# Will this change to a Trainium2 kernel pass its check?

The kernel runs 4 model parts in a row (deberta, fastc, griffin, zamba) on the 8 cores of one Trainium2 chip. It is written with Tile and Bass and kept as a source tree under src/, which a build step joins into one file. The check builds it, runs it in the instruction-level simulator with the race detector on, and compares the outputs with a reference. The source before the change passes.

## The change

~~~diff
--- a/src/common/kit.py
+++ b/src/common/kit.py
@@ -2,6 +2,7 @@
 from src.common.exchange import Window
 BF, F32 = mybir.dt.bfloat16, mybir.dt.float32
 AF, ALU = mybir.ActivationFunctionType, mybir.AluOpType
+ROOT = AF.Abs_reciprocal_sqrt
 ds = bass.ds
 class Kit:
     def __init__(self, tc, ins, outs):
--- a/src/common/norms.py
+++ b/src/common/norms.py
@@ -1,16 +1,19 @@
 from src.common import warm
 from src.common.arena import Span
-from src.common.kit import AF, ALU, F32
+from src.common.kit import AF, ALU, F32, ROOT
 CHUNK = 256
 WARM_BANK, WARM = 3, 9
 def spans(first, last):
     return [Span("ln_stats", 24 * 3, first, last, copies=2), Span("ln_mv", 8, first, last, copies=2), Span("ln_rstd", 4, first, last, copies=2)]
-def rstd_of(k, var, n, eps, scale=1.0):
+def rstd_of(k, var, n, eps, scale=1.0, on_act=True):
     nc, r = k.nc, k.sb("ln_rstd", [128, 1], F32)
-    nc.vector.tensor_scalar(out=r[:n], in0=var, scalar1=scale, scalar2=eps, op0=ALU.mult, op1=ALU.add)
-    nc.gpsimd.tensor_tensor(out=r[:n], in0=r[:n], in1=k["neghalf"][:n], op=ALU.pow)
+    if on_act:
+        nc.scalar.activation(out=r[:n], in_=var, func=ROOT, bias=k[f"eps{eps}"][:n], scale=scale)
+    else:
+        nc.vector.tensor_scalar(out=r[:n], in0=var, scalar1=scale, scalar2=eps, op0=ALU.mult, op1=ALU.add)
+        nc.gpsimd.tensor_tensor(out=r[:n], in0=r[:n], in1=k["neghalf"][:n], op=ALU.pow)
     return r[:n]
-def layer_stats(k, x, eps, parts=(), add=None, dummies=WARM, jobs=0):
+def layer_stats(k, x, eps, parts=(), add=None, dummies=WARM, jobs=0, on_act=True):
     k.idle(jobs, True)
     warm.keep(k, WARM_BANK, dummies)
     n, width = x.shape
@@ -22,7 +25,7 @@
         for at in range(lo, hi, CHUNK):
             k.nc.vector.bn_stats(out=st[:n, at // CHUNK, :], in_=x[:, at : at + CHUNK])
     k.nc.vector.bn_aggr(out=mv[:n], in_=st[:n].rearrange("p a b -> p (a b)"))
-    return mv[:n, 0:1], rstd_of(k, mv[:n, 1:2], n, eps)
+    return mv[:n, 0:1], rstd_of(k, mv[:n, 1:2], n, eps, on_act=on_act)
 def normalize(k, out, x, mean, rstd):
     k.nc.vector.tensor_scalar(out=out, in0=x, scalar1=mean, scalar2=rstd, op0=ALU.subtract, op1=ALU.mult)
 def affine(k, out, between, x, mean, rstd, gain, bias):
--- a/src/common/rms.py
+++ b/src/common/rms.py
@@ -1,6 +1,5 @@
 from src.common.arena import Span
-from src.common.kit import AF, ALU, BF, F32
-ROOT = AF.Abs_reciprocal_sqrt
+from src.common.kit import AF, ALU, BF, F32, ROOT
 def spans(prefix, n, first, last, factors=1, wide=1, sums=1):
     return [Span(f"{prefix}_sq", 2 * n * wide, first, last, copies=2), Span(f"{prefix}_ss", 4 * n, first, last, copies=sums),
             Span(f"{prefix}_rms", 4 * n // 128, first, last, copies=sums), Span(f"{prefix}_rb", 4 * n, first, last, copies=factors)]
--- a/src/deberta/mlp.py
+++ b/src/deberta/mlp.py
@@ -1,5 +1,5 @@
 from src.common import norms
-from src.common.kit import AF, F32
+from src.common.kit import AF, F32, ROOT
 from src.common.matmul import pieces
 from src.common.mlp import CHUNK, Block, feed_forward
 from src.deberta.config import D, EPS, KD, KF, NEXT, OWN
@@ -10,8 +10,7 @@
     def up(kt, c):
         return k.stream.get(f"d_up{c // 2}")[:, kt, c % 2 * CHUNK : (c % 2 + 1) * CHUNK]
     block = Block("d_up", up, [k.stream.get(f"d_up{i}") for i in range(3)], lambda m: k.stream.get(f"d_down{m // 8}")[:, m % 8, :], KD, KF, AF.Gelu_apprx_tanh, k["d_bups"], (k["d_ba"], k["d_bdown"]))
-    feed_forward(k, block, parts, hT, hid, (2, 3, 6), (4, 5), between)
-    k.table(AF.Silu)
+    feed_forward(k, block, parts, hT, hid, (2, 3, 6), (4, 5), lambda: (k.table(ROOT), between()))
     k.stream.advance("d.end")
     y, n, y0 = k.sb("d_y2", [OWN, D], F32), k.sb("d_n2", [OWN, D], F32), k.sb("y0", [OWN, D])
     meanwhile()
--- a/src/deberta/output.py
+++ b/src/deberta/output.py
@@ -1,6 +1,6 @@
 from src.common import norms
 from src.common.arena import Banks
-from src.common.kit import ALU, F32, ds
+from src.common.kit import AF, ALU, F32, ds
 from src.common.matmul import narrow, pieces
 from src.deberta.config import D, EPS, KD, OWN
 def run(k):
@@ -18,5 +18,6 @@
     hT = k.sb("d_hT", [128, KD, OWN])
     cols = k["d_cols_"]
     norms.turn_affine(k, Banks(k, [4, 5]), n[:], hT, lambda i: cols.at("ga", i), lambda i: cols.at("ba", i))
+    k.table(AF.Gelu_apprx_tanh)
     nc.vector.tensor_tensor(out=k.sb("d_x1", [OWN, D], F32)[:], in0=n[:], in1=k["d_ga"][:], op=ALU.mult)
 
--- a/src/fastc/attention.py
+++ b/src/fastc/attention.py
@@ -26,9 +26,6 @@
         nc.gpsimd.tensor_copy(out=out[(slice(None), *dst)], in_=out[(slice(None), *src)])
     k.window.post("mix", out[:].rearrange("p s t -> p (s t)"), rearrange="R (a b) (S t) -> S (R b) a t", sizes={"b": RUN})
     k.stream.advance("f.out", k["f_mixr"][0:1, 0, 0:16])
-    nc.gpsimd.tensor_copy(out=k.sb("tick", [1, 16])[:], in_=k["f_mixr"][0:1, 0, 0:16])
-    k.window.deliver(k["y0"][:])
-    k.stream.start_aside("g_yu")
     k.table(AF.Sigmoid)
     warm.keep(k, 3, 14)
 
--- a/src/fastc/conv.py
+++ b/src/fastc/conv.py
@@ -6,7 +6,9 @@
 def gated(k):
     nc, cols, w = k.nc, k["f_cols_"], k.stream.get("f_pw1")
     n, hT = k.sb("f_n", [WIN, D]), k.sb("f_hT", [128, KD, WIN])
-    mean, rstd = norms.layer_stats(k, k["f_x2"][:], EPS, dummies=11)
+    mean, rstd = norms.layer_stats(k, k["f_x2"][:], EPS, dummies=11, on_act=False)
+    k.window.deliver(k["y0"][:])
+    k.stream.start_aside("g_yu")
     norms.normalize(k, n[:], k["f_x2"][:], mean, rstd)
     norms.turn_affine(k, Banks(k, [4, 5]), n[:], hT, lambda f: cols.at("g_c", f), lambda f: cols.at("b_c", f), order=k["f_perm"][:])
     sig, uT = k.sb("f_sig", [128, KD, WIN], F32), k.sb("f_uT", [128, KD, WIN])
@@ -27,12 +29,11 @@
 def run(k):
     nc, cols = k.nc, k["f_cols_"]
     uT = gated(k)
-    k.stream.start_aside("g_ri")
     ps = k.ps(0, [128, D], F32)
     for f in range(KD):
         accumulate(nc, ps[:OWN, f * 128 : (f + 1) * 128], [(uT[:, f, j : j + OWN], k["f_diag"][:, j, f, :]) for j in range(TAPS)])
     n, sT = k.sb("f_n", [OWN, D]), k.sb("f_sT", [128, KD, OWN])
-    mean, rstd = norms.layer_stats(k, ps[:OWN], EPS)
+    mean, rstd = norms.layer_stats(k, ps[:OWN], EPS, on_act=False)
     banks = Banks(k, [4, 5])
     for lo in range(0, KD, 2):
         def silu(_, turned, lo=lo):
--- a/src/fastc/ffn.py
+++ b/src/fastc/ffn.py
@@ -4,14 +4,14 @@
 from src.common.matmul import pieces
 from src.common.mlp import CHUNK, Block, feed_forward
 from src.fastc.config import D, EPS, KD, KF, OWN
-def block(k, i, x, row, out, between, meanwhile=None, jobs=0, dummies=0):
+def block(k, i, x, row, out, between, meanwhile, jobs=0, dummies=0, on_act=True):
     nc, cols = k.nc, k["f_cols_"]
     n, hT, hid = k.sb("f_n", [OWN, D]), k.sb("f_hT", [128, KD, OWN]), k.sb(f"f_hid{i}", [128, KF, OWN])
-    mean, rstd = norms.layer_stats(k, x, EPS, dummies=dummies, jobs=jobs)
+    mean, rstd = norms.layer_stats(k, x, EPS, dummies=dummies, jobs=jobs, on_act=on_act)
     norms.normalize(k, n[:], x, mean, rstd)
     norms.turn_affine(k, Banks(k, [4, 5]), n[:], hT, lambda f: cols.at(f"g_f{i}", f), lambda f: cols.at(f"b_f{i}", f))
-    if meanwhile:
-        meanwhile()
+    k.table(AF.Silu)
+    meanwhile()
     parts = pieces(k, (0,), OWN, D)
     def up(kt, c):
         return k.stream.get(f"f_up{i}{c // 2}")[:, kt, c % 2 * CHUNK : (c % 2 + 1) * CHUNK]
@@ -21,5 +21,5 @@
 def first(k, between, meanwhile):
     block(k, 1, k["y0"][:, :D], k["f_bf1"], k.sb("f_x1", [128, D], F32)[:OWN], between, meanwhile, dummies=4)
 def second(k, between):
-    block(k, 2, k["f_x3"][:], k["f_bf2"], k.sb("f_x4", [OWN, D], F32)[:], between, jobs=4)
+    block(k, 2, k["f_x3"][:], k["f_bf2"], k.sb("f_x4", [OWN, D], F32)[:], between, lambda: k.stream.start_aside("g_ri"), jobs=4, on_act=False)
 
--- a/src/fastc/qkv.py
+++ b/src/fastc/qkv.py
@@ -1,6 +1,6 @@
 from src.common import norms, warm
 from src.common.arena import Banks
-from src.common.kit import ALU, F32, ds
+from src.common.kit import AF, ALU, F32, ds
 from src.common.matmul import accumulate
 from src.common.softmax import Job
 from src.common.stream import Bundle
@@ -51,6 +51,7 @@
     return Job(0, groups, out=[("act", lambda: k.nc.scalar.copy(out=va[:], in_=ps[:, : 6 * HD].rearrange("p (t e) -> p t e", t=6)))])
 def run(k, meanwhile):
     gather(k)
+    k.table(AF.Exp)
     edges(k)
     prepare(k)
     meanwhile()
--- a/src/griffin/inproj.py
+++ b/src/griffin/inproj.py
@@ -15,7 +15,6 @@
     norms.turn(k, Banks(k, [6]), y1[:], KB, evac)
     k.window.post("h", y1T[:].rearrange("p k t j -> p k (t j)"), repeat="R p k f -> S p k (R f)")
     nc.scalar.activation(out=sq[:], in_=y1[:], func=AF.Square, accum_out=ss[:OWN, 0:1])
-    k.idle(3, True)
     rstd = norms.rstd_of(k, ss[:OWN, 0:1], OWN, EPS, 1.0 / BLOCK)
     ps, row = k.ps(7, [128, OWN], F32), k.sb("g_row", [1, OWN], F32)
     nc.tensor.matmul(ps[:1], lhsT=rstd, rhs=k["ident32"][:OWN, :OWN], start=True, stop=True)
--- a/src/schedule.py
+++ b/src/schedule.py
@@ -1,8 +1,8 @@
 from contextlib import ExitStack
-from src.common import consts, export, mlp, rms, warm
+from src.common import consts, export, mlp, warm
 from src.common.arena import Arena, Banks
 from src.common.counts import CountSets
-from src.common.kit import AF, Kit
+from src.common.kit import AF, ROOT, Kit
 from src.common.stream import Stream
 from src.deberta import attention as d_attention
 from src.deberta import inputs as d_inputs
@@ -44,6 +44,7 @@
 def build_griffin(k):
     k["g_cols_"].build(k, 4)
     g_inputs.build(k)
+    k.table(ROOT)
 def build_zamba(k):
     k["z_cols_"].build(k, 6)
     z_inputs.build(k)
@@ -52,7 +53,7 @@
     d_qkv.first(k)
     d_attention.run(k)
     k.rank("scalar")
-    k.table(AF.Gelu_apprx_tanh)
+    k.table(ROOT)
     f_inputs.patterns(k)
     f_inputs.spread_tables(k)
     d_output.run(k)
@@ -76,18 +77,17 @@
     z_inputs.fold_weights(k)
     k.t["y1_root"] = y1 = export.rows(k, 1, 96, 512)
     g_inproj.expect(k, y1)
-    f_ffn.second(k, lambda: g_inputs.fold_weights(k))
+    f_ffn.second(k, lambda: (g_inputs.fold_weights(k), k.table(ROOT)))
     f_tail.run(k)
 def griffin(k):
     g_inproj.gather(k)
     g_inproj.prepare(k)
     z_inputs.build_rest(k)
-    k.idle(9, True)
-    warm.keep(k, 4, 3)
+    k.idle(12, True)
     g_inproj.residual(k)
+    parts = [g_inproj.project(k, half) for half in range(2)]
     k.window.deliver(k["y1"][:])
     export.store(k, 1, k["y1_root"])
-    parts = [g_inproj.project(k, half) for half in range(2)]
     k.idle(4)
     g_channels.expect(k, **z_inproj.destinations(k))
     k.table(AF.Exp)
@@ -96,7 +96,7 @@
     for send in sends[0]:
         send()
     sends.append(g_recurrent.scan(k, 1, sums[1], *parts[1]))
-    k.table(rms.ROOT)
+    k.table(ROOT)
     warm.keep(k, 3, 8)
     g_output.send_squares(k, 0, g_output.project(k, 0, 10))
     for send in sends[1]:
@@ -107,7 +107,7 @@
     squares = []
     hiddens[0].gated(lambda: squares.append(g_output.project(k, 1, 0)))
     g_output.send_squares(k, 1, squares[0])
-    k.table(rms.ROOT)
+    k.table(ROOT)
     hiddens[0].down()
     hiddens[1].norm()
 def zamba(k):
@@ -115,7 +115,7 @@
     last = k["g_hiddens"][1]
     last.product(0, 0)
     last.gated(lambda: None)
-    k.table(rms.ROOT)
+    k.table(ROOT)
     z_inproj.prepare(k)
     g_mlp.finish(k, 0)
     z_inproj.gather(k)
@@ -145,7 +145,7 @@
     z_output.project(k, 0, mixes[0][1])
     for t in range(2):
         z_output.send_squares(k, t, squares[t])
-    k.table(rms.ROOT)
+    k.table(ROOT)
     z_output.project(k, 1, mixes[1][1])
     k.window.deliver(g_mlp.rows(k, 1)[:], 1)
     export.store(k, 2, y2[1], 256)
--- a/src/zamba/inputs.py
+++ b/src/zamba/inputs.py
@@ -30,6 +30,9 @@
 def build(k):
     cols = k["z_cols_"]
     gains(k, "z_gains", 2 * KB, lambda i: cols.at("g_a", i))
+    neg = k.sb("z_negA", [HEADS, 1], F32)
+    k.nc.scalar.activation(out=neg[:], in_=cols.at("a_log"), func=AF.Exp)
+    k.nc.vector.tensor_scalar(out=neg[:], in0=neg[:], scalar1=-1.0, scalar2=None, op0=ALU.mult)
 def build_rest(k):
     nc, cols = k.nc, k["z_cols_"]
     nc.vector.tensor_copy(out=k.sb("z_skip", [128, HEADS], F32)[:], in_=k["z_skip16"][:])
@@ -37,9 +40,6 @@
     diag = k.sb("z_diag", [128, TILES, TAPS, 128])
     for i in range(TILES):
         diagonals(k, diag[:, i], 128, lambda j: cols.at(f"taps{i}", j), 0.5)
-    neg = k.sb("z_negA", [HEADS, 1], F32)
-    nc.scalar.activation(out=neg[:], in_=cols.at("a_log"), func=AF.Exp)
-    nc.vector.tensor_scalar(out=neg[:], in0=neg[:], scalar1=-1.0, scalar2=None, op0=ALU.mult)
 def fold_weights(k):
     wf = k.sb("z_wf", [128, KB, COLS])
     def part(at, n):
--- a/src/zamba/plan.py
+++ b/src/zamba/plan.py
@@ -10,7 +10,7 @@
     out = [
         s("z_h", KB * ROW, "g.proj", "z.ssd"), s("z_ss8", 2 * ROW, "g.proj", "z.proj"), s("z_x", 2 * ROW, "z.proj", "z.out"), s("z_wf", KB * COLS * 2, "f.ffn2", "z.ssd"), s("z_gains", 2 * KB * 256, "f.qkv", "g.out"),
         s("z_diag", TAPS * TILES * 256, "g.in", "z.conv"), s("z_mask", 256, "d.end", "z.ssd"), s("z_sel", HEADS * 256, "d.end", "z.ssd"), s("z_run3", ROW, "d.end", "z.ssd"), s("z_dskip", HEADS * 256, "g.in", "z.ssd"), s("z_one", 4 * TOKENS, "d.end", "z.ssd"),
-        s("z_negA", 4, "g.in", "z.ssd"), s("z_skip", 4 * HEADS, "g.in"), s("z_dtw", 2 * KB * HEADS * 2, "d.mlp", "z.in"), s("z_skip16", 2 * HEADS, "d.out", "g.in"),
+        s("z_negA", 4, "f.qkv", "z.ssd"), s("z_skip", 4 * HEADS, "g.in"), s("z_dtw", 2 * KB * HEADS * 2, "d.mlp", "z.in"), s("z_skip16", 2 * HEADS, "d.out", "g.in"),
         s("z_gz", 2 * HEADS * ROW, "z.conv", "z.ssd"), s("z_gzo", 2 * HEADS * ROW, "z.conv", "z.ssd"), s("z_t", 2 * ROW, "z.conv", copies=3), s("z_th", 2 * ROW, "z.conv", copies=3), s("z_ct", 2 * ROW, "z.proj", "z.conv", copies=3), s("z_rest", 2 * ROW, "z.proj", "z.conv"), s("z_mid", ROW, "z.proj", "z.conv"), s("z_u", TILES * (TOKENS + PAD + 1) * 2, "z.in", "z.conv"),
         s("z_uc", TILES * ROW, "z.proj", "z.ssd"), s("z_dt", 2 * ROW, "z.proj", "z.ssd", copies=4), s("z_run", 64, "z.proj", "z.ssd"),
         s("z_G", 384 * 2, "z.conv", "z.ssd"), s("z_fade", HEADS * 384 * 2, "z.conv", "z.ssd"), s("z_link", HEADS * 384 * 2, "z.conv", "z.ssd"),
~~~

## Review

The change moves activation tables, the delivery of y0, two asides and the z_negA tile. Which lines of src/ define or call deliver, start_aside, table and rank, and which define advance and idle?

~~~text
$ grep -rnE 'deliver\(|start_aside|\.table\(|def table|def advance|def idle|\.rank\(|def rank|"tick"' src
src/griffin/inproj.py:35:    f = k.rank("gpsimd") % 4
src/griffin/plan.py:27:    r = k.rank(engine)
src/deberta/output.py:11:        nc.vector.tensor_copy(out=own[:], in_=halves[:, :, ds(k.rank("vector") // 4 * OWN, OWN)])
src/deberta/inputs.py:10:    first = POS - TOKENS - Q + 1 - k.rank("sync") % 2 * Q
src/deberta/inputs.py:30:    third.dma_start(out=own[:], in_=x[ds(k.rank("sync") * OWN, OWN), :])
src/deberta/inputs.py:50:        nc.vector.tensor_copy(out=xq[:, f, ::-1], in_=xT[:, f, ds(k.rank("vector") % 2 * Q, Q)])
src/deberta/mlp.py:14:    k.table(AF.Silu)
src/schedule.py:54:    k.rank("scalar")
src/schedule.py:55:    k.table(AF.Gelu_apprx_tanh)
src/schedule.py:88:    k.window.deliver(k["y1"][:])
src/schedule.py:93:    k.table(AF.Exp)
src/schedule.py:99:    k.table(rms.ROOT)
src/schedule.py:110:    k.table(rms.ROOT)
src/schedule.py:118:    k.table(rms.ROOT)
src/schedule.py:131:            k.window.deliver(g_mlp.rows(k, 0)[:])
src/schedule.py:148:    k.table(rms.ROOT)
src/schedule.py:150:    k.window.deliver(g_mlp.rows(k, 1)[:], 1)
src/schedule.py:154:        k.window.deliver(z_output.finish(k, t)[:], 2 + t)
src/common/kit.py:13:    def rank(self, engine):
src/common/kit.py:23:    def table(self, func):
src/common/kit.py:27:    def idle(self, count, act_only=False):
src/common/export.py:15:    k.nc.sync.dma_start(out=k.outs[index][first : first + n, :], in_=part.buf, cond=k.rank("sync") < 1)
src/common/stream.py:32:    def advance(self, stage, after=None, count=99, queue=None):
src/common/stream.py:34:            tick = self.kit.sb("tick", [1, 16], after.dtype)
src/common/stream.py:39:    def start_aside(self, name):
src/common/consts.py:6:    return [Span("ident", 256, first, last), Span("ident32", 512, first, last), Span("ones", 256, first, last), Span("neghalf", 4, first, last), Span("spare", 4, first, last), Span("ones8", 512, first, last), Span("ones32", 512, first, last), Span("tick", 64, first, last, copies=2), Span("pick", 
src/common/exchange.py:28:    def deliver(self, src, i=0):
src/fastc/inputs.py:35:    nc.gpsimd.tensor_copy(out=side[:, 0:1], in_=mask[:, ds(k.rank("gpsimd"), 1)])
src/fastc/inputs.py:36:    nc.gpsimd.tensor_copy(out=side[:, 1:2], in_=mask[:, ds(k.rank("gpsimd") + 2, 1)])
src/fastc/conv.py:30:    k.stream.start_aside("g_ri")
src/fastc/attention.py:29:    nc.gpsimd.tensor_copy(out=k.sb("tick", [1, 16])[:], in_=k["f_mixr"][0:1, 0, 0:16])
src/fastc/attention.py:30:    k.window.deliver(k["y0"][:])
src/fastc/attention.py:31:    k.stream.start_aside("g_yu")
src/fastc/attention.py:32:    k.table(AF.Sigmoid)
src/fastc/qkv.py:24:    x1, (first, last), rank = k["f_x1"], k["f_edges"], k.rank("scalar")
src/zamba/inproj.py:14:    k.nc.gpsimd.tensor_copy(out=k.sb("z_x", [128, 2, TOKENS])[:], in_=k["z_h"][:, ds((k.rank("gpsimd") % 4) * 2, 2), :])
src/zamba/inproj.py:28:    k.table(AF.Exp)
src/zamba/plan.py:25:    group = (k.rank(engine) // 4) * STATE
src/zamba/plan.py:26:    at = [k.rank(engine) * CH + i * 128 for i in range(HEADS)] + [group + INNER, group + INNER + 2 * STATE]
src/zamba/plan.py:33:    z, u, group = tiles("w_z"), tiles("w_u"), (k.rank("sync") // 4) * STATE
(41 lines in all)
~~~

The src/schedule.py hunks of the change reorder the griffin phase and the tables. In which order does schedule.py call the phases up to f_tail?

~~~text
$ cat -n src/schedule.py | sed -n '1,80p'
1	from contextlib import ExitStack
2	from src.common import consts, export, mlp, rms, warm
3	from src.common.arena import Arena, Banks
4	from src.common.counts import CountSets
5	from src.common.kit import AF, Kit
6	from src.common.stream import Stream
7	from src.deberta import attention as d_attention
8	from src.deberta import inputs as d_inputs
9	from src.deberta import mlp as d_mlp
10	from src.deberta import output as d_output
11	from src.deberta import plan as d_plan
12	from src.deberta import qkv as d_qkv
13	from src.deberta.config import STAGES as D_STAGES
14	from src.fastc import attention as f_attention
15	from src.fastc import conv as f_conv
16	from src.fastc import ffn as f_ffn
17	from src.fastc import inputs as f_inputs
18	from src.fastc import output as f_output
19	from src.fastc import plan as f_plan
20	from src.fastc import qkv as f_qkv
21	from src.fastc import tail as f_tail
22	from src.fastc.config import STAGES as F_STAGES
23	from src.griffin import channels as g_channels
24	from src.griffin import inproj as g_inproj
25	from src.griffin import inputs as g_inputs
26	from src.griffin import mlp as g_mlp
27	from src.griffin import output as g_output
28	from src.griffin import plan as g_plan
29	from src.griffin import recurrent as g_recurrent
30	from src.griffin.config import STAGES as G_STAGES
31	from src.zamba import inproj as z_inproj
32	from src.zamba import inputs as z_inputs
33	from src.zamba import output as z_output
34	from src.zamba import plan as z_plan
35	from src.zamba import ssd as z_ssd
36	from src.zamba.config import STAGES as Z_STAGES
37	STAGES = D_STAGES + F_STAGES + G_STAGES + Z_STAGES
38	def load_inputs(k):
39	    d_inputs.load(k)
40	    f_inputs.load(k)
41	def load_later_inputs(k):
42	    g_inputs.load(k)
43	    z_inputs.load(k)
44	def build_griffin(k):
45	    k["g_cols_"].build(k, 4)
46	    g_inputs.build(k)
47	def build_zamba(k):
48	    k["z_cols_"].build(k, 6)
49	    z_inputs.build(k)
50	def deberta(k):
51	    d_inputs.turn_x(k)
52	    d_qkv.first(k)
53	    d_attention.run(k)
54	    k.rank("scalar")
55	    k.table(AF.Gelu_apprx_tanh)
56	    f_inputs.patterns(k)
57	    f_inputs.spread_tables(k)
58	    d_output.run(k)
59	    def behind_up():
60	        z_inputs.load_steps(k)
61	        f_inputs.build(k)
62	        load_later_inputs(k)
63	    return d_mlp.run(k, behind_up, lambda: f_inputs.turn(k))
64	def fastc(k, rest):
65	    y0 = export.rows(k, 0, 96, 768)
66	    f_qkv.expect(k, y0)
67	    def behind_norm():
68	        rest()
69	        z_inputs.patterns(k)
70	    f_ffn.first(k, lambda: build_griffin(k), behind_norm)
71	    f_qkv.run(k, lambda: build_zamba(k))
72	    f_attention.run(k)
73	    export.store(k, 0, y0)
74	    f_output.run(k)
75	    f_conv.run(k)
76	    z_inputs.fold_weights(k)
77	    k.t["y1_root"] = y1 = export.rows(k, 1, 96, 512)
78	    g_inproj.expect(k, y1)
79	    f_ffn.second(k, lambda: g_inputs.fold_weights(k))
80	    f_tail.run(k)
~~~

Lines 70 to 80 of src/schedule.py give the phase order up to f_tail. Are eps tiles of the names that rstd_of now looks up placed and filled in consts.py?

~~~text
$ cat -n src/common/consts.py | sed -n '1,60p'
1	from src.common import warm
2	from src.common.arena import Span
3	from src.common.kit import ALU, BF, F32
4	EPS = (1e-5, 1e-6)
5	def spans(first, last):
6	    return [Span("ident", 256, first, last), Span("ident32", 512, first, last), Span("ones", 256, first, last), Span("neghalf", 4, first, last), Span("spare", 4, first, last), Span("ones8", 512, first, last), Span("ones32", 512, first, last), Span("tick", 64, first, last, copies=2), Span("pick", 4 * 104 * 2, first, last)] + [Span(f"eps{e}", 4, first, last) for e in EPS]
7	def diagonal(nc, tile, base=0):
8	    nc.gpsimd.memset(tile, 1.0)
9	    nc.gpsimd.affine_select(out=tile, in_=tile, pattern=[[-1, tile.shape[-1]]], compare_op=ALU.is_equal, fill=0.0, base=base, channel_multiplier=1)
10	def build(k):
11	    nc = k.nc
12	    diagonal(nc, k.sb("ident", [128, 128], BF)[:])
13	    warm.build(k)
14	    diagonal(nc, k.sb("ident32", [128, 128], F32)[:])
15	    nc.gpsimd.memset(k.sb("ones", [128, 128], BF)[:], 1.0)
16	    pick = k.sb("pick", [128, 4, 104], BF)
17	    nc.gpsimd.memset(pick[:], 1.0)
18	    nc.gpsimd.affine_select(out=pick[:], in_=pick[:], pattern=[[-32, 4], [0, 104]], compare_op=ALU.is_equal, fill=0.0, base=0, channel_multiplier=1)
19	    nc.gpsimd.memset(k.sb("neghalf", [128, 1], F32)[:], -0.5)
20	    for name, n in (("ones8", 8), ("ones32", 128)):
21	        nc.gpsimd.memset(k.sb(name, [n, 128], F32)[:], 1.0)
22	    for e in EPS:
23	        nc.gpsimd.memset(k.sb(f"eps{e}", [128, 1], F32)[:], e)
~~~

The grep placed deliver at line 28 of src/common/exchange.py. Which semaphores, queues and counts do post, deliver and close use?

~~~text
$ cat -n src/common/exchange.py | sed -n '1,70p'
1	from concourse import mybir
2	from concourse.libnrt import PhysicalAddress, get_dma_mask_from_physical, logical_to_physical_core_id
3	CORES = 8
4	GROUPS = [list(range(CORES))]
5	ROOT_ENGINES = 4
6	def route_to_root(arm):
7	    rank = arm.logical % CORES
8	    root = logical_to_physical_core_id(arm.logical - rank, arm.node_id_4, trn_type="TRN2")
9	    free = get_dma_mask_from_physical(arm.pa.phys, root)
10	    usable = [e for e in range(16) if free >> e & 1]
11	    first = rank * ROOT_ENGINES
12	    mask = sum(1 << usable[(first + i) % len(usable)] for i in range(ROOT_ENGINES))
13	    return rank, PhysicalAddress.from_phys(root), mask
14	class Part:
15	    def __init__(self, buf, place, src=None):
16	        self.buf, self.place, self.src = buf, place, src
17	class Window:
18	    def __init__(self, kit, dsts, roots=()):
19	        self.kit, self.dsts, self.roots = kit, dsts, roots
20	        outs = [*dsts.values()] + [root.buf for root in roots]
21	        self.block = kit.tc.collective(replica_groups=GROUPS, shared_outs=outs, sems=len(outs))
22	        self.cc = self.block.__enter__()
23	        self.sems = dict(zip([*dsts, *range(len(roots))], self.cc.sems))
24	    def post(self, name, src, **pattern):
25	        cc, dst, sem = self.cc, self.dsts[name], self.sems[name]
26	        inc = cc.remote_dma_broadcast_einops(dst, src, remote_sem=sem, **pattern)
27	        cc.wait_inc(sem, inc, acquire=[dst])
28	    def deliver(self, src, i=0):
29	        cc, root, sem = self.cc, self.roots[i], self.sems[i]
30	        for arm in self.kit.tc.SwitchCoreId([mybir.EngineType.Pool]):
31	            rank, pa, mask = route_to_root(arm)
32	            cc.remote_dma(root.place(rank), src, remote_sem=sem, pid=pa.pnc, routing_id=pa.rid, dma_engine_mask=mask)
33	            if rank == 0:
34	                cc.wait_inc(sem, CORES * ROOT_ENGINES, acquire=[root.buf])
35	    def close(self):
36	        self.block.__exit__(None, None, None)
~~~

Lines 1 to 80 of src/schedule.py use stage names only by import. Which values has each EPS, which stage lists exist, and which lines name g_yu, g_ri, y0 or eps tiles in src/?

~~~text
$ grep -rnE 'EPS\b.*=|STAGES =|g_yu|g_ri|"y0"|z_negA|eps|rms\.ROOT|ROOT\b|a_log' src
src/griffin/config.py:9:EPS = 1e-6
src/griffin/config.py:10:STAGES = ["g.in", "g.proj", "g.gate", "g.scan", "g.out", "g.mlp", "g.down", "g.end"]
src/griffin/inproj.py:25:    ps, rb = k.ps(6 + half, [128, HALF], F32), k.sb("g_rin", [128, HALF], F32)
src/griffin/inputs.py:31:    for job in jobs(k, wf, lambda: k.stream.get("g_yu"), "g_gains", KB):
src/griffin/recurrent.py:7:    w, every, out = k.stream.get("g_ri"), k[f"g_u{half}"], []
src/griffin/plan.py:12:        s("g_y1T", KB * OWN * 2, "g.in"), s("g_ysq", 512 * 2, "g.in"), s("g_row", OWN * 4, "g.in"), s("g_rs", 768 * 4, "f.ffn2", "g.proj"), s("g_rin", 2 * HROW, "g.proj", copies=2), s("g_ty", 2 * HROW, "g.proj", copies=2),
src/griffin/plan.py:53:        Load("g_yu", [128, KD, 2 * CH], lambda: channels("w_y", "w_u"), "f.out", "f.ffn2", aside=True),
src/griffin/plan.py:56:        Load("g_ri", [128, KR, 2 * CH], lambda: channels("w_r", "w_i"), "f.conv", "g.gate", aside=True),
src/deberta/config.py:7:EPS = 1e-5
src/deberta/config.py:10:STAGES = ["d.in", "d.qkv", "d.attn", "d.out", "d.mlp", "d.end"]
src/deberta/output.py:8:    parts, steps = pieces(k, (0, 1), OWN, D), []
src/deberta/output.py:12:        steps += [(own[:, g, :], w[:n, 4 * i + g, :]) for g in range(4)]
src/deberta/output.py:13:    narrow(k, parts, lambda i: steps[i][0], lambda i: steps[i][1], len(steps), (k["d_bo"],), 2)
src/deberta/mlp.py:16:    y, n, y0 = k.sb("d_y2", [OWN, D], F32), k.sb("d_n2", [OWN, D], F32), k.sb("y0", [OWN, D])
src/deberta/plan.py:19:        Span("d_y2", D * 4, "d.end", "f.ffn1"), Span("d_n2", D * 4, "d.end", "f.ffn1"), Span("y0", D * 2, "d.end", "f.out"),
src/schedule.py:37:STAGES = D_STAGES + F_STAGES + G_STAGES + Z_STAGES
src/schedule.py:60:        z_inputs.load_steps(k)
src/schedule.py:99:    k.table(rms.ROOT)
src/schedule.py:110:    k.table(rms.ROOT)
src/schedule.py:118:    k.table(rms.ROOT)
src/schedule.py:148:    k.table(rms.ROOT)
src/common/rms.py:3:ROOT = AF.Abs_reciprocal_sqrt
src/common/rms.py:21:def factors(k, prefix, bank, every, count, eps):
src/common/rms.py:26:    k.nc.scalar.activation(out=r[:], in_=ps[:], func=ROOT, bias=k[f"eps{eps}"][:], scale=1.0 / count)
src/common/rms.py:28:def inverse(k, prefix, bank, every, count, eps):
src/common/rms.py:32:    k.nc.scalar.activation(out=rb[:], in_=ps[:], func=ROOT, bias=k[f"eps{eps}"][:], scale=1.0 / count)
src/common/consts.py:4:EPS = (1e-5, 1e-6)
src/common/consts.py:6:    return [Span("ident", 256, first, last), Span("ident32", 512, first, last), Span("ones", 256, first, last), Span("neghalf", 4, first, last), Span("spare", 4, first, last), Span("ones8", 512, first, last), Span("ones32", 512, first, last), Span("tick", 64, first, last, copies=2), Span("pick", 
src/common/consts.py:23:        nc.gpsimd.memset(k.sb(f"eps{e}", [128, 1], F32)[:], e)
src/common/softmax.py:31:        steps = {"S": self.scores, "M": self.maximum, "E": self.exp, "R": self.factor, "Z": self.scale, "T": self.turn, "C": self.copy}
src/common/softmax.py:40:                    steps[token[0]](int(token[1:]))
src/common/norms.py:8:def rstd_of(k, var, n, eps, scale=1.0):
src/common/norms.py:10:    nc.vector.tensor_scalar(out=r[:n], in0=var, scalar1=scale, scalar2=eps, op0=ALU.mult, op1=ALU.add)
src/common/norms.py:13:def layer_stats(k, x, eps, parts=(), add=None, dummies=WARM, jobs=0):
src/common/norms.py:25:    return mv[:n, 0:1], rstd_of(k, mv[:n, 1:2], n, eps)
src/fastc/config.py:6:EPS = 1e-5
src/fastc/config.py:7:STAGES = ["f.ffn1", "f.qkv", "f.attn", "f.out", "f.conv", "f.ffn2", "f.end"]
src/fastc/tail.py:6:    mean, rstd = norms.layer_stats(k, x4[:], EPS, dummies=2, jobs=5)
src/fastc/conv.py:9:    mean, rstd = norms.layer_stats(k, k["f_x2"][:], EPS, dummies=11)
src/fastc/conv.py:30:    k.stream.start_aside("g_ri")
(53 lines in all)
~~~

Line 19 of src/deberta/plan.py ends y0 at f.out, while the change delivers y0 in gated; lines 6 and 23 of consts.py show the eps tiles for 1e-05 and 1e-06. What does export.store at line 15 read, and what makes it wait for the delivery?

~~~text
$ cat -n src/common/export.py | sed -n '1,40p'
1	from src.common.exchange import CORES, Part
2	from src.common.kit import BF
3	def rows(k, index, n, f):
4	    buf = k.nc.dram_tensor(f"root_out{index}", [CORES * n, f], BF)[:, :]
5	    return Part(buf, lambda r: buf[r * n : (r + 1) * n, :])
6	def columns(k, index, a, f, part=0):
7	    buf = k.nc.dram_tensor(f"root_out{index}_{part}", [a * 128, CORES * f], BF)[:, :]
8	    parts = buf.rearrange("(a p) f -> p a f", p=128)
9	    return Part(buf, lambda r: parts[:, :, r * f : (r + 1) * f])
10	def tile(k, name, f):
11	    buf = k.sb(name, [128, CORES * f], BF)[:]
12	    return Part(buf, lambda r: buf[:, r * f : (r + 1) * f])
13	def store(k, index, part, first=0):
14	    n = part.buf.shape[0]
15	    k.nc.sync.dma_start(out=k.outs[index][first : first + n, :], in_=part.buf, cond=k.rank("sync") < 1)
~~~

Line 74 of src/schedule.py runs f_output.run between the old and the new place of the deliver. Does output.py open a window or take tiles that begin after f.out?

~~~text
$ cat -n src/fastc/output.py | sed -n '1,40p'
1	from src.common.kit import ALU, F32
2	from src.common.matmul import narrow, pieces
3	from src.fastc.config import D, WIN
4	def run(k):
5	    parts, w, got = pieces(k, (0,), WIN, D), k.stream.get("f_wo"), k["f_mixr"]
6	    narrow(k, parts, lambda a: got[:, a, :], lambda a: w[:, a, :], got.shape[1], (k["f_bo"],))
7	    x2 = k.sb("f_x2", [WIN, D], F32)
8	    k.nc.vector.tensor_tensor(out=x2[:], in0=parts[0][1], in1=k["f_x1"][:WIN], op=ALU.add)
~~~

Line 9 of src/fastc/conv.py is the layer_stats call after which the change puts the deliver and the g_yu aside. Which tiles does conv.py take before and after that point?

~~~text
$ cat -n src/fastc/conv.py | sed -n '1,60p'
1	from src.common import norms
2	from src.common.arena import Banks
3	from src.common.kit import AF, ALU, F32
4	from src.common.matmul import accumulate, narrow, pieces, wide
5	from src.fastc.config import D, EDGE, EPS, KD, OWN, TAPS, WIN
6	def gated(k):
7	    nc, cols, w = k.nc, k["f_cols_"], k.stream.get("f_pw1")
8	    n, hT = k.sb("f_n", [WIN, D]), k.sb("f_hT", [128, KD, WIN])
9	    mean, rstd = norms.layer_stats(k, k["f_x2"][:], EPS, dummies=11)
10	    norms.normalize(k, n[:], k["f_x2"][:], mean, rstd)
11	    norms.turn_affine(k, Banks(k, [4, 5]), n[:], hT, lambda f: cols.at("g_c", f), lambda f: cols.at("b_c", f), order=k["f_perm"][:])
12	    sig, uT = k.sb("f_sig", [128, KD, WIN], F32), k.sb("f_uT", [128, KD, WIN])
13	    def evac(m, ps):
14	        f = m % KD
15	        if m < KD:
16	            nc.scalar.activation(out=sig[:, f, :], in_=ps, func=AF.Sigmoid, bias=cols.at("b_pw1", KD + f), scale=1.0)
17	            for i, part in enumerate((slice(0, EDGE), slice(WIN - EDGE, WIN))):
18	                if m == KD - 1:
19	                    nc.vector.tensor_scalar(out=sig[:, :, part], in0=sig[:, :, part], scalar1=k["f_side"][:, i : i + 1], scalar2=None, op0=ALU.mult)
20	        else:
21	            nc.vector.scalar_tensor_tensor(out=uT[:, f, :], in0=ps, scalar=cols.at("b_pw1", f), in1=sig[:, f, :], op0=ALU.add, op1=ALU.mult)
22	    def weight(kt, m):
23	        at = ((m + KD) % (2 * KD)) * 128
24	        return w[:, kt, at : at + 128]
25	    wide(k, Banks(k, [2, 3, 6, 7]), 2 * KD, WIN, weight, lambda kt: hT[:, kt, :], KD, evac)
26	    return uT
27	def run(k):
28	    nc, cols = k.nc, k["f_cols_"]
29	    uT = gated(k)
30	    k.stream.start_aside("g_ri")
31	    ps = k.ps(0, [128, D], F32)
32	    for f in range(KD):
33	        accumulate(nc, ps[:OWN, f * 128 : (f + 1) * 128], [(uT[:, f, j : j + OWN], k["f_diag"][:, j, f, :]) for j in range(TAPS)])
34	    n, sT = k.sb("f_n", [OWN, D]), k.sb("f_sT", [128, KD, OWN])
35	    mean, rstd = norms.layer_stats(k, ps[:OWN], EPS)
36	    banks = Banks(k, [4, 5])
37	    for lo in range(0, KD, 2):
38	        def silu(_, turned, lo=lo):
39	            for i in range(2):
40	                f = lo + i
41	                nc.scalar.activation(out=sT[:, f, :], in_=turned[:, i, :], func=AF.Silu, bias=cols.at("b_dw", f), scale=cols.at("g_dw", f))
42	        part = slice(lo * 128, (lo + 2) * 128)
43	        norms.normalize(k, n[:, part], ps[:OWN, part], mean, rstd)
44	        norms.turn(k, banks, n[:, part], 2, silu)
45	    w = k.stream.get("f_pw2")
46	    parts = pieces(k, (1,), OWN, D)
47	    narrow(k, parts, lambda f: sT[:, f, :], lambda f: w[:, f, :], KD, (k["f_bpw2"],))
48	    nc.vector.tensor_tensor(out=k.sb("f_x3", [OWN, D], F32)[:], in0=parts[0][1], in1=k["f_x2"][:OWN], op=ALU.add)
~~~

Line 19 of src/deberta/plan.py ends y0 at f.out, so a tile that begins later may lie on its bytes, be it of fastc or of another part (g_ri of griffin begins at f.conv). Which lives does src/fastc/plan.py give, above all those that begin at f.conv?

~~~text
$ cat -n src/fastc/plan.py | sed -n '1,60p'
1	from src.common import norms, softmax, vectors
2	from src.common.arena import Span
3	from src.common.columns import Columns, row, rows_of
4	from src.common.stream import Load
5	from src.fastc.config import D, FF, HD, HEADS, KD, KF, OWN, RUN, TAPS, TOKENS, WIN
6	GAINS = {"gout": "g_out", "bout": "b_out"}
7	ROWS = {"bf1": "b_f1down", "bo": "b_o", "bpw2": "b_pw2", "bf2": "b_f2down"}
8	def spans():
9	    s = Span
10	    out = [
11	        s("f_n", D * 2, "f.ffn1", "f.end", copies=2), s("f_hT", KD * WIN * 2, "f.ffn1", "f.end", copies=2),
12	        s("f_bup1", FF // 4 * 2, "d.in", "f.ffn1"), s("f_bup2", FF // 4 * 2, "d.in", "f.ffn2"), s("f_hid1", KF * OWN * 2, "f.ffn1"), s("f_hid2", KF * OWN * 2, "f.ffn2"),
13	        s("f_x1", D * 4, "f.ffn1", "f.out"),
14	        s("f_hall", KD * TOKENS * 2, "f.ffn1", "f.attn"),
15	        s("f_cs", 6 * 32 * 2, "d.in", "d.out", copies=2), s("f_cs4", 6 * 128 * 2, "d.out", "d.end", copies=2), s("f_C", TOKENS * 2, "d.end", "f.qkv"), s("f_S", TOKENS * 2, "d.end", "f.qkv"),
16	        s("f_sign", 8, "d.out", "d.end"), s("f_mask", 40, "d.out", "f.conv"), s("f_side", 8, "d.out", "f.conv"),
17	        s("f_perm", WIN * 2, "d.out", "f.conv"), s("f_diag", TAPS * KD * 256, "d.mlp", "f.conv"),
18	        s("f_rot", 384 * 4, "f.qkv", copies=4), s("f_qT", TOKENS, "f.qkv", "f.attn", copies=2), s("f_kT", TOKENS * 2, "f.qkv", "f.attn"),
19	        s("f_va", 6 * HD * 2, "f.qkv", "f.attn"), s("f_mix", 8 * WIN * 2, "f.attn", "f.out"), s("f_mixr", HD // RUN * WIN * 2, "f.ffn1", "f.out"),
20	        s("f_x2", D * 4, "f.out", "f.ffn2"), s("f_sig", KD * WIN * 4, "f.conv"), s("f_uT", KD * WIN * 2, "f.conv"),
21	        s("f_sT", KD * OWN * 2, "f.conv"), s("f_cv", D * 4, "f.conv"), s("f_x3", D * 4, "f.conv", "f.end"),
22	        s("f_x4", D * 4, "f.end"), s("f_n5", D * 4, "f.end"), s("y1", D * 2, "f.end", "g.end"),
23	    ]
24	    out += vectors.spans("f", {n: D for n in GAINS} | {"rows1": len(ROWS) * D}, "d.in", "f.end")
25	    out += Columns.spans("f_cols", 87, "d.in", "d.end", "f.end")
26	    return out + softmax.spans("f.attn", "f.attn", 384) + norms.spans("f.ffn1", "f.end")
27	def columns(ins):
28	    def v(name):
29	        return ins["fastc_" + name]
30	    def swap(x):
31	        return x[32:64], x[0:32]
32	    entries = [(n, rows_of(v(n))) for n in ("g_f1", "b_f1", "g_a", "b_a", "g_c", "b_c", "b_pw1", "g_dw", "b_dw", "g_f2", "b_f2")]
33	    entries.append(("taps", [(0, v("taps").rearrange("j (f w) -> (j f) w", w=128))]))
34	    entries += [("bv", row(v("b_v"))), ("bqk", row(v("b_q"), v("b_k"))), ("bsw", row(*swap(v("b_q")), *swap(v("b_k"))))]
35	    return Columns("f_cols", entries)
36	def loads(ins):
37	    every = slice(None)
38	    def tiles(name):
39	        return ins["fastc_" + name].rearrange("(k p) n -> p k n", p=128)
40	    def whole(name, shape, src, when, until):
41	        return Load(name, shape, [((every,) * len(shape), src)], when, until)
42	    def ffn(i, when_up, when_down, until):
43	        up, down = tiles(f"w_f{i}up"), tiles(f"w_f{i}down")
44	        out = [whole(f"f_up{i}{c}", [128, KD, 1024], up[:, :, c * 1024 : (c + 1) * 1024], when_up, until) for c in range(FF // 1024)]
45	        return out + [whole(f"f_dn{i}{c}", [128, 8, D], down[:, c * 8 : (c + 1) * 8, :], when_down, until) for c in range(KF // 8)]
46	    wq, wk, wv = tiles("w_q"), tiles("w_k"), tiles("w_v")
47	    parts = [wq, wk, wq[:, :, 32:64], wq[:, :, 0:32], wk[:, :, 32:64], wk[:, :, 0:32], wv]
48	    pieces, c = [], 0
49	    for ap in parts:
50	        pieces.append(((every, every, slice(c, c + ap.shape[2])), ap))
51	        c += ap.shape[2]
52	    wo = ins["fastc_w_o"].rearrange("(h a b) n -> h b a n", h=HEADS, b=RUN)
53	    wo = [((slice(h * RUN, (h + 1) * RUN), every, every), wo[h]) for h in range(HEADS)]
54	    mid = [
55	        Load("f_qkv", [128, KD, c], pieces, "d.mlp", "f.attn"), Load("f_wo", [128, HD // RUN, D], wo, "d.mlp", "f.out", whole=True),
56	        whole("f_pw1", [128, KD, 1024], tiles("w_pw1"), "d.mlp", "f.conv"), whole("f_pw2", [128, KD, D], tiles("w_pw2"), "d.mlp", "f.conv"),
57	    ]
58	    return ffn(1, "d.out", "d.out", "f.ffn1") + mid + ffn(2, "d.end", "f.qkv", "f.ffn2")
~~~

Lines 20 to 34 of src/common/exchange.py declare root.buf as a shared output and acquire it after the sends on the core of rank 0. Which lines of lib/concourse/tile.py hold the collective of a tile context?

~~~text
$ grep -rnE 'def .*collective|class .*Collective|synchronizes|acquire_for_writing: |before.*acquire|without.*acquire' lib/concourse/tile.py
(library or docs, not printed)
~~~

The grep pointed to TileCollectiveContext at line 603 of lib/concourse/tile.py. Does its text forbid or order an access to a shared output ahead of the acquire?

~~~text
$ cat -n lib/concourse/tile.py | sed -n '603,682p'
(library or docs, not printed)
~~~

Line 66 of src/schedule.py passes y0 to f_qkv.expect, and the change adds an Exp table after gather in src/fastc/qkv.py. Does qkv.py open one window for both y0 and mix, so that the shared output is live at line 73?

~~~text
$ cat -n src/fastc/qkv.py | sed -n '8,64p'
8	HALF = TOKENS // 2
9	WAIT = 32
10	def expect(k, root):
11	    k.t["f_edges"] = every = [k.nc.dram_tensor(f"f_edges{i}", [8 * EDGE, D], F32)[:, :] for i in range(2)]
12	    k.open(root, hall=k.sb("f_hall", [128, KD // 2, 2 * TOKENS])[:], first=every[0], last=every[1], mix=k.sb("f_mixr", [128, HD // RUN, WIN])[:])
13	def gather(k):
14	    nc, cols, x1 = k.nc, k["f_cols_"], k["f_x1"]
15	    n, (hT, parts) = k.sb("f_n", [OWN, D]), norms.pair_tile(k, "f_hT", KD, OWN)
16	    mean, rstd = norms.layer_stats(k, x1[:OWN], EPS)
17	    norms.normalize(k, n[:], x1[:OWN], mean, rstd)
18	    norms.turn_affine(k, Banks(k, [4, 5]), n[:], parts, lambda f: cols.at("g_a", f), lambda f: cols.at("b_a", f))
19	    k.window.post("hall", hT, repeat="R p k f -> S p k (R f)")
20	def edges(k):
21	    for name, row in (("first", 0), ("last", OWN - EDGE)):
22	        k.window.post(name, k["f_x1"][row : row + EDGE], repeat="R p f -> S (R p) f")
23	def take_edges(k):
24	    x1, (first, last), rank = k["f_x1"], k["f_edges"], k.rank("scalar")
25	    near = Bundle(k, "f_near", k.nc.scalar)
26	    near.dma_start(out=x1[OWN : OWN + EDGE], in_=last[ds((rank + 7) % 8 * EDGE, EDGE), :])
27	    near.dma_start(out=x1[OWN + EDGE : WIN], in_=first[ds((rank + 1) % 8 * EDGE, EDGE), :])
28	    near.start(first, last)
29	def prepare(k):
30	    k.t["f_qTs"] = [k.sb("f_qT", [128, HALF]) for _ in range(2)]
31	    for tile in (*k["f_qTs"], k.sb("f_kT", [128, TOKENS])):
32	        k.nc.gpsimd.memset(tile[64:], 0.0)
33	def project(k):
34	    nc, w, cols = k.nc, k.stream.get("f_qkv"), k["f_cols_"]
35	    banks = Banks(k, [0, 1, 2, 3])
36	    for lo in (0, HALF):
37	        turned = []
38	        for at, bias, table in ((0, "bqk", "f_C"), (128, "bsw", "f_S")):
39	            ps = banks.take([128, HALF], F32)
40	            accumulate(nc, ps[:], [(w[:, f, at : at + 128], norms.pair_part(k["f_hall"], f, lo, HALF)) for f in range(KD)])
41	            t = k.sb("f_rot", [128, HALF], F32)
42	            nc.vector.scalar_tensor_tensor(out=t[:], in0=ps[:], scalar=cols.at(bias), in1=k[table][:, lo : lo + HALF], op0=ALU.add, op1=ALU.mult)
43	            turned.append(t)
44	        for i, (engine, out) in enumerate(((nc.gpsimd, k["f_qTs"][lo // HALF][:64]), (nc.vector, k["f_kT"][:64, lo : lo + HALF]))):
45	            part = slice(64 * i, 64 * i + 64)
46	            engine.tensor_tensor(out=out, in0=turned[0][part], in1=turned[1][part], op=ALU.add)
47	def values(k, ps):
48	    va, w = k.sb("f_va", [128, 6, HD]), k.stream.get("f_qkv")
49	    def groups():
50	        return [(ps[:, t * HD : (t + 1) * HD], [(norms.pair_part(k["f_hall"], f, t * 128, 128), w[:, f, 256:320]) for f in range(KD)]) for t in range(6)]
51	    return Job(0, groups, out=[("act", lambda: k.nc.scalar.copy(out=va[:], in_=ps[:, : 6 * HD].rearrange("p (t e) -> p t e", t=6)))])
52	def run(k, meanwhile):
53	    gather(k)
54	    edges(k)
55	    prepare(k)
56	    meanwhile()
57	    k.stream.advance("f.qkv", k["f_hall"][0:1, 0, 0:16])
58	    take_edges(k)
59	    warm.keep(k, 3, WAIT)
60	    project(k)
~~~

Does the run report the store of line 73 against the moved delivery?

## Verdict

1. The change takes window.deliver(y0) out of attention.py, line 30, and puts it into gated in conv.py. schedule.py, line 73, still calls export.store(k, 0, y0) after f_attention.run and before f_output.run and f_conv.run.
2. Before, deliver traced wait_inc with acquire=[root.buf] (exchange.py, line 34) ahead of the store, so the sync DMA of export.py, line 15, waited for the 8 * 4 increments on core 0.
3. Now the store is traced ahead of that acquire. By the docstring of TileCollectiveContext in tile.py, it is acquire= or acquire_for_writing= of wait_inc that announces data as ready; the token alone does not. The entry barrier belongs to the window opened at qkv.py, line 12, so it cannot hold remote writers back until this later read. On core 0 the store reads root_out0 while the other cores' writes arrive unordered: a data race, which the detector likely reports.
4. y0 ends at f.out (deberta/plan.py, line 19). f_output.run takes f_x2, which begins at f.out, and gated takes f_n and f_hT from f.ffn1 before deliver; f_sig and f_uT come after it. No early taker of the y0 bytes was found.
5. The eps names match (consts.py, lines 4 and 23; 1e-5 and 1e-6). z_negA gains life from f.qkv, after its columns are built. The y1 store still follows its delivery.
6. Open: DRAM tracking of the remote writes, and compile order on Pool.

Forecast: data race.

## The check

~~~text
tile_stack_deberta_fastc_griffin_zamba.py: 50 modules, 2043 lines
E   concourse.bass_interp.WorkerRaceCondition: Worker process crashed during simulation: 1 (exit code 1)
E   Worker 1 raised bass_rust.RaceCondition: Multi-core race on root_out0: prior op issued by core 0, current op issued by core 0 (detected on core 0)
E   READ(root_out0) without proper synchronization with prior op WRITE(root_out0) that updates collective_6_88 to 4, but this READ only waited on collective_6_88 >= 0. The current op is SDMA packets on HWDGE queue of SP (qSPDynamicHW) engines 0,1,2,3,4,5,6,7,8,9,10,11,12,13,14,15 (#193 on engine 0).
E   Prior Instruction I-2007 :  PL RemoteDMAHostgenTriggerAnt wait:S[monotonic_255]>=R[Pool_monotonic_255_cnt] out=[dt.bfloat16@root_out0_set:[[1, 1], [1, 73728]]] in=[dt.bfloat16@y0_0_1304_set:[[768, 96], [1, 768]]] local_sem_update=SyncUpdate(sync_type='semaphore', id=161, ant_name='DMAHOSTGEN0_88', update_mode='sem-add-imm', update_value=4, update_reg=None) dma_engine_masks=[15] alu_ops=[0] n_srcs=[1] n_dsts=[1] dst_core_ids=[4] dst_routing_ids=[0] dst_write_sems=[142] dst_write_sem_names=['collective_6_88'] src_core_ids=[256] src_read_sems=[256] src_read_sem_names=['']  layer=timed_kernel
E   Current Instruction I-1971 :  SP DMACopy out=[dt.bfloat16@out_0_set:R[SP_tmp_12076][[18432, 32], [1, 18432]], R64[SP_bcreg1_lo:SP_bcreg1_hi]] in=[dt.bfloat16@root_out0_set:[[18432, 32], [1, 18432]], R64[SP_bcreg1_lo:SP_bcreg1_hi]] queue=qSPDynamicHW mode=Copy oob_is_err=False cce_op=AluOpType.bypass single_packet=False ant_dge_precooked=False  update:S[DMAHW1_88]+=16 layer=timed_kernel
E   Prior WRITE AP: PhysicalAccessPattern(ap=[[1, 1], [1, 73728]], offset=0, dtype=dt.bfloat16, dynamic_ap_info=None, memref='root_out0', memsetref='root_out0_set', shape_register=None, bass_ap=None)
E   Current READ AP: PhysicalAccessPattern(ap=[[18432, 32], [1, 18432]], offset=0, dtype=dt.bfloat16, dynamic_ap_info=None, memref='root_out0', memsetref='root_out0_set', shape_register=None, bass_ap=None)
E   Shadow view of prior WRITE:1341
E   Shadow view of current READ:1521
E   Prior Instruction Traceback:
E     File "test_sim_stack_deberta_fastc_griffin_zamba.py", line 1161, in test_tile_stack_deberta_fastc_griffin_zamba
E       _rtest()
E     File "test_sim_stack_deberta_fastc_griffin_zamba.py", line 867, in test_tile_stack_deberta_fastc_griffin_zamba
E       _ret = tile_stack_deberta_fastc_griffin_zamba_kernel(tc, ins, outs)
E     File "src/main.py:9, in tile_stack_deberta_fastc_griffin_zamba_kernel
E       schedule__run(tc, ins, outs)
E     File "src/schedule.py:167, in schedule__run
E       schedule__fastc(k, schedule__deberta(k))
E     File "src/schedule.py:76, in schedule__fastc
E       fastc_conv__run(k)
E     File "src/fastc/conv.py:31, in fastc_conv__run
E       uT = fastc_conv__gated(k)
E     File "src/fastc/conv.py:10, in fastc_conv__gated
E       k.window.deliver(k["y0"][:])
E     File "src/common/exchange.py:32, in deliver
E       cc.remote_dma(root.place(rank), src, remote_sem=sem, pid=pa.pnc, routing_id=pa.rid, dma_engine_mask=mask)
E     File "concourse/tile.py", line 1128, in remote_dma
E   Current Instruction Traceback:
E     File "test_sim_stack_deberta_fastc_griffin_zamba.py", line 1161, in test_tile_stack_deberta_fastc_griffin_zamba
E       _rtest()
E     File "test_sim_stack_deberta_fastc_griffin_zamba.py", line 867, in test_tile_stack_deberta_fastc_griffin_zamba
E       _ret = tile_stack_deberta_fastc_griffin_zamba_kernel(tc, ins, outs)
E     File "src/main.py:9, in tile_stack_deberta_fastc_griffin_zamba_kernel
E       schedule__run(tc, ins, outs)
E     File "src/schedule.py:167, in schedule__run
E       schedule__fastc(k, schedule__deberta(k))
E     File "src/schedule.py:74, in schedule__fastc
E       common_export__store(k, 0, y0)
E     File "src/common/export.py:15, in common_export__store
E       k.nc.sync.dma_start(out=k.outs[index][first : first + n, :], in_=part.buf, cond=k.rank("sync") < 1)
E   caused by RuntimeError: in instruction I-1971: OpDebugInfo(OpDebugInfoData { op_name: None, tensorizer_id: None, filename: Some("tile_stack_deberta_fastc_griffin_zamba.py"), lineno: Some(339), bass_funcname: Some("common_export__store"), kernel_name: Some("test_tile_stack_deberta_fastc_griffin_zamba:timed_kernel"), 
1 failed
~~~

## Finding the cause

The run answered that the sync read of root_out0 at line 74 of src/schedule.py met the Pool send of conv.py line 10 with only a wait of 0 on collective_6_88, so DRAM is tracked. Which lines of the changed fastc phase can take the store behind the delivery and ahead of the next window?

~~~text
$ cat -n src/schedule.py | sed -n '62,104p'
62	        f_inputs.build(k)
63	        load_later_inputs(k)
64	    return d_mlp.run(k, behind_up, lambda: f_inputs.turn(k))
65	def fastc(k, rest):
66	    y0 = export.rows(k, 0, 96, 768)
67	    f_qkv.expect(k, y0)
68	    def behind_norm():
69	        rest()
70	        z_inputs.patterns(k)
71	    f_ffn.first(k, lambda: build_griffin(k), behind_norm)
72	    f_qkv.run(k, lambda: build_zamba(k))
73	    f_attention.run(k)
74	    export.store(k, 0, y0)
75	    f_output.run(k)
76	    f_conv.run(k)
77	    z_inputs.fold_weights(k)
78	    k.t["y1_root"] = y1 = export.rows(k, 1, 96, 512)
79	    g_inproj.expect(k, y1)
80	    f_ffn.second(k, lambda: (g_inputs.fold_weights(k), k.table(ROOT)))
81	    f_tail.run(k)
82	def griffin(k):
83	    g_inproj.gather(k)
84	    g_inproj.prepare(k)
85	    z_inputs.build_rest(k)
86	    k.idle(12, True)
87	    g_inproj.residual(k)
88	    parts = [g_inproj.project(k, half) for half in range(2)]
89	    k.window.deliver(k["y1"][:])
90	    export.store(k, 1, k["y1_root"])
91	    k.idle(4)
92	    g_channels.expect(k, **z_inproj.destinations(k))
93	    k.table(AF.Exp)
94	    sums = [g_recurrent.gates(k, half, banks) for half, banks in enumerate(((0, 1, 2), (3, 6, 7)))]
95	    sends = [g_recurrent.scan(k, half, sums[half], *parts[half]) for half in range(1)]
96	    for send in sends[0]:
97	        send()
98	    sends.append(g_recurrent.scan(k, 1, sums[1], *parts[1]))
99	    k.table(ROOT)
100	    warm.keep(k, 3, 8)
101	    g_output.send_squares(k, 0, g_output.project(k, 0, 10))
102	    for send in sends[1]:
103	        send()
104	    k.t["g_hiddens"] = hiddens = [g_mlp.Hidden(k, half, banks) for banks in [Banks(k, [0, 1, 2, 3])] for half in range(2)]
~~~

The run placed the unordered read on the SP queue, from export.store. Which other lines of src/ put DMAs on the sync queue or advance the stream, so that a later store on that queue can be weighed?

~~~text
$ grep -rnE 'nc\.sync|advance\(|export\.store|\.open\(' src
src/griffin/inproj.py:9:    k.open(root, h=k.sb("g_h", [128, KB // 2, 2 * 768])[:], rs=k.sb("g_rs", [1, 768], F32)[:], **channels.channel_tiles(k, "u"))
src/griffin/channels.py:14:    k.open(**names, **more)
src/deberta/inputs.py:21:        nc.sync.dma_start(out=xs[:, a, :], in_=rows[:, a, :])
src/deberta/inputs.py:22:    k.stream.advance("d.in", count=1, queue=nc.scalar)
src/deberta/inputs.py:23:    first, second, third = (Bundle(k, f"d_small{i}", nc.scalar if i == 0 else nc.sync) for i in range(3))
src/deberta/inputs.py:34:    k.stream.advance("d.in")
src/deberta/mlp.py:7:    k.stream.advance("d.mlp")
src/deberta/mlp.py:14:    k.stream.advance("d.end")
src/deberta/attention.py:12:    k.open(**{f"mix{i}": k.sb(f"d_mixr{i}", [len_, 8, OWN])[:] for i, len_ in enumerate((128, 64))})
src/deberta/attention.py:33:    k.stream.advance("d.out", k["d_mixr1"][0:1, 0, 0:16])
src/schedule.py:74:    export.store(k, 0, y0)
src/schedule.py:90:    export.store(k, 1, k["y1_root"])
src/schedule.py:127:            k.stream.advance("z.proj", k["z_h"][0:1, 0, 0:16])
src/schedule.py:132:            export.store(k, 2, y2[0])
src/schedule.py:151:    export.store(k, 2, y2[1], 256)
src/schedule.py:155:        export.store(k, 3, y3[t], 128 * t)
src/common/export.py:15:    k.nc.sync.dma_start(out=k.outs[index][first : first + n, :], in_=part.buf, cond=k.rank("sync") < 1)
src/common/stream.py:32:    def advance(self, stage, after=None, count=99, queue=None):
src/common/stream.py:35:            self.kit.nc.sync.dma_start(out=tick[:, : after.shape[-1]], in_=after)
src/common/stream.py:37:            self.start(self.loads.pop(0), queue or self.kit.nc.sync)
src/common/stream.py:55:        self.kit, self.name, self.queue, self.moves = kit, name, queue or kit.nc.sync, []
src/fastc/attention.py:28:    k.stream.advance("f.out", k["f_mixr"][0:1, 0, 0:16])
src/fastc/qkv.py:12:    k.open(root, hall=k.sb("f_hall", [128, KD // 2, 2 * TOKENS])[:], first=every[0], last=every[1], mix=k.sb("f_mixr", [128, HD // RUN, WIN])[:])
src/fastc/qkv.py:58:    k.stream.advance("f.qkv", k["f_hall"][0:1, 0, 0:16])
src/zamba/output.py:9:    k.open(*roots, **{f"{name}{t}": tile[:] for name, tiles in (("got", k["z_gots"]), ("ss", k["z_sss"])) for t, tile in enumerate(tiles)})
~~~

The greps showed no other sync DMA in src/ traced between the store at line 74 and the store at line 90 of src/schedule.py, and the y1 window opens at line 79. The patch moves the y0 store behind f_conv.run, ahead of that window. Does the read of root_out0 then wait for the arrivals, and does anything else fail?

The message names a READ of root_out0 by the SP DMA of export.store (export.py line 15, from schedule.py line 74) against the WRITE by the Pool remote DMA of deliver (exchange.py line 32, from conv.py line 10). The read waited for collective_6_88 >= 0, while the write raises it to 4. The change moved deliver from fastc/attention.py into gated, which f_conv.run calls (conv.py line 31) and which so runs from line 76 of schedule.py, and left the store at line 74. The acquire of root.buf in deliver (exchange.py line 34) governs later accesses, so a store traced ahead of it carries no wait for the 8 * 4 increments. The sync queue then reads root_out0 unordered with the cores' deliveries.

~~~diff
--- a/src/schedule.py
+++ b/src/schedule.py
@@ -71,9 +71,9 @@
     f_ffn.first(k, lambda: build_griffin(k), behind_norm)
     f_qkv.run(k, lambda: build_zamba(k))
     f_attention.run(k)
-    export.store(k, 0, y0)
     f_output.run(k)
     f_conv.run(k)
+    export.store(k, 0, y0)
     z_inputs.fold_weights(k)
     k.t["y1_root"] = y1 = export.rows(k, 1, 96, 512)
     g_inproj.expect(k, y1)
~~~

The store follows the acquire of root_out0, so the race on that buffer should disappear and out_0 should hold the delivered rows. The later delivery of y0, the g_yu aside and the moved tables stay as changed. The check likely passes.

~~~text
tile_stack_deberta_fastc_griffin_zamba.py: 50 modules, 2043 lines
Relative error of output 0 in the simulator: 3.491e-03
Relative error of output 1 in the simulator: 4.760e-03
Relative error of output 2 in the simulator: 7.048e-03
Relative error of output 3 in the simulator: 8.094e-03
1 passed
~~~

The fix was run again with one part left out at a time (lines of the changed kernel):
- src/schedule.py:74: needed; without it: E   concourse.bass_interp.WorkerRaceCondition: Worker process crashed during simulation: 1 (exit code 1)
- src/schedule.py:77: needed; without it: E   AssertionError: relative error 1.000000e+00 > 2e-2 in output 0

## Why

The change moved the delivery of y0 from src/fastc/attention.py into gated of src/fastc/conv.py, but left export.store(k, 0, y0) ahead of f_conv.run in src/schedule.py. The store was thus traced ahead of both the send in deliver and the wait_inc that acquires root.buf. The race detector reported the store's read of root_out0 on the SP queue against deliver's Pool remote DMA: the write updates collective_6_88 to 4, the read waited only for >= 0. With the store moved behind f_conv.run, the check passed. With the early store kept as well, WorkerRaceCondition came back; with no store at all, output 0 had relative error 1.

In these runs, a store of root_out0 traced ahead of its delivery raced, while the versions with the store traced only behind the delivery and its acquire passed.

Read before the verdict: src/schedule.py:1-80, src/common/consts.py:1-60, src/common/exchange.py:1-70, src/common/export.py:1-40, src/fastc/output.py:1-40, src/fastc/conv.py:1-60, src/fastc/plan.py:1-60, lib/concourse/tile.py:603-682, src/fastc/qkv.py:8-64.
